# Will this change to a Trainium2 kernel pass its check?

The kernel runs 3 model parts in a row (dino, conformer, roberta) on the 8 cores of one Trainium2 chip. It is written with Tile and Bass and kept as a source tree under src/, which a build step joins into one file. The check builds it, runs it in the instruction-level simulator with the race detector on, and compares the outputs with a reference. The source before the change passes.

## The change

~~~diff
--- a/src/common/constants.py
+++ b/src/common/constants.py
@@ -17,8 +17,10 @@
             self.eps[value] = tile([P, 1], F32, f"eps{len(self.eps)}")
             nc.vector.memset(self.eps[value][:], value)
         self.minus_half = tile([P, 1], F32, "minus_half")
+        self.half = tile([P, P], BF16, "half")
     def more(self):
         self.nc.gpsimd.memset(self.minus_half[:], -0.5)
+        self.nc.gpsimd.tensor_scalar(self.half[:], self.ident_f[:], 0.5, None, ALU.mult)
 def diagonal(nc, ap, base=0, pattern=None):
     nc.gpsimd.affine_select(
         out=ap, in_=ap, compare_op=ALU.not_equal, fill=1.0, base=base, pattern=pattern or [[-1, P]], channel_multiplier=1
--- a/src/roberta/attention.py
+++ b/src/roberta/attention.py
@@ -134,19 +134,17 @@
             bias = k.params.qkv("b_v", self.layer, s=2 * g + j)
             scale_shift(k.nc, self.mixT[X][:, 2 * g + j, :], ps[:, j, :], None, bias, on_act)
         k.release(ps)
+    def o_residual(self, X, ch):
+        k, sums = self.k, self.sums[X]
+        self.ps["o", X, ch] = k.bank([P, 512])
+        sums.begin(ch, self.ps["o", X, ch])
+        k.last_pe = sums.add_rows(ch, k.const.half, k.res[0, X])
     def o_mm(self, X, ch, g):
-        k, sums = self.k, self.sums[X]
-        if g == 0:
-            self.ps["o", X, ch] = k.bank([P, 512])
-            sums.begin(ch, self.ps["o", X, ch])
-        mix, w_o = lambda kk: self.mixT[X][:, kk, :], lambda kk, cols: k.o(self.layer, kk, cols)
-        k.last_pe = sums.add(ch, mix, w_o, range(2 * g, 2 * g + 2), last=g == 1)
+        mix, w_o = lambda kk: self.mixT[X][:, kk, :], lambda kk, cols: self.k.o(self.layer, kk, cols)
+        self.k.last_pe = self.sums[X].add(ch, mix, w_o, range(2 * g, 2 * g + 2), last=g == 1)
     def o_send(self, X, ch, on_act=True):
         k, ps = self.k, self.ps["o", X, ch]
         copy(k.nc, k.u[0, X][:, col(ch)], ps[:], on_act)
         k.release(ps)
         send(k, 0, X, ch, k.u[0, X])
-    def with_residual(self, X, ch):
-        res = self.k.res[0, X][:, col(ch)]
-        add(self.k.nc, res, res, self.k.u[0, X][:, col(ch)])
 
--- a/src/roberta/config.py
+++ b/src/roberta/config.py
@@ -11,7 +11,7 @@
 VP = 66
 EPS = 1e-5
 COLS = [(0, 512), (512, 512), (512, 384), (896, 128), (0, 384), (384, 640)]
-LAST_PART = 5
+LAST_PARTS = 4, 5
 def col(ch):
     first, n = COLS[ch]
     return slice(first, first + n)
--- a/src/roberta/layer.py
+++ b/src/roberta/layer.py
@@ -12,7 +12,7 @@
         for row in ((0, 0), (1, 0), (0, 1), (1, 1), (0, 2), (1, 2)):
             k.params.broadcast_rows(*row)
         add(k.nc, k.scratch[:], k.scratch[:], k.scratch[:], k.nc.gpsimd)
-    steps("RB0 RB1 rA aB0 aB1 gB nB0 nB1" if layer == 0 else "w14 RB0 RB1 rA aB0 aB1 gB@p nB0 nB1")
+    steps("rA aB0 aB1 gB nB0 nB1" if layer == 0 else "w14 rA aB0 aB1 gB@p nB0 nB1")
     steps("DNA0 DNA1 tB0 eB0 eB1 eB2 eB3 tB1 tB2 eB4 eB5 eB6 eB7 DNA2")
     ffn.up(1, range(0, 2))
     steps("DNA3 fuA0 fuA1 w12 rB" if layer == 0 else "DNA3 fuA0 fuA1 rB")
@@ -27,7 +27,7 @@
     steps("exp dnB0 dnB1 dnB2 dnB3 fuB0 ftA0 feA0 feA1 feA2 feA3 ftA1 ftA2 feA4@a feA5@a feA6@a feA7@a dnB20 dnB21 dnB22 dnB23 fuB2")
     steps("dnB30 dnB31 dnB32 dnB33")
 def _ffn_last(k, steps):
-    steps("RB0 RB1 rA aB0 aB1 gB@p nB0 nB1")
+    steps("rA aB0 aB1 gB@p nB0 nB1")
     steps("dnA0 dnA1 dnA2 dnA3 fuA0 tB0 eB0 eB1 eB2 eB3 tB1 tB2 eB4 eB5 eB6 eB7")
     steps("dnA10 dnA11 dnA12 dnA13 fuA1 rB faA0 faA1 fgA@p")
     finish_a(k, steps.norm(1, 0))
--- a/src/roberta/norm.py
+++ b/src/roberta/norm.py
@@ -16,8 +16,8 @@
     def sum(self, ch):
         k = self.k
         r = receive(k, self.site, self.X, ch)
-        own = k.u[1, self.X] if self.site else k.res[0, self.X]
-        add(k.nc, self.z[:, col(ch)], own[:, col(ch)], r[:, col(ch)])
+        u = k.u[self.site, self.X]
+        add(k.nc, self.z[:, col(ch)], u[:, col(ch)], r[:, col(ch)])
     def count(self, ch):
         self.moments.count(self.z[:, col(ch)])
     def aggregate(self, on_pool=False):
--- a/src/roberta/plan.py
+++ b/src/roberta/plan.py
@@ -3,7 +3,7 @@
 from src.common.names import P
 from src.common.program import Layer
 from src.common.stream import Load, k_tiles
-from src.roberta.config import D, DL, F, KD, LAST_PART, NL, TEXTS
+from src.roberta.config import D, DL, F, KD, NL, TEXTS
 SLAB = 8192
 STAGES = ("roberta.first", "roberta.rest")
 REGIONS = rows(
@@ -30,7 +30,7 @@
 ARRIVALS = [(site, half, ch) for site in range(2) for half in range(2) for ch in range(2)] + [(1, 1, 3)]
 DONES = [(half, ch) for half in range(2) for ch in range(2)] + [(1, 3)]
 ROWS = [(0, 0), (1, 4), (1, 5)]
-ROW_SEMS = [("rows", X, ch, text) for X, ch in ROWS for text in (range(TEXTS) if ch == LAST_PART else (None,))]
+ROW_SEMS = [("rows", X, ch, text) for X, ch in ROWS for text in (range(TEXTS) if X else (None,))]
 BLOCK = Block(*ARRIVALS, *DONES, *ROW_SEMS, "rows_sent")
 RING = [(f"roberta.slabs{j}", i * SLAB) for j, n in enumerate((4, 6, 4)) for i in range(n)]
 USES = {"w_k": 64, "w_q": 64, "w_v": 16, "w_o": 16, "w_up": 64, "w_down": 16}
--- a/src/roberta/steps.py
+++ b/src/roberta/steps.py
@@ -50,7 +50,7 @@
             "D": lambda: att.divide(X, n),
             "xT": lambda: att.mix_T(X, n),
             "xc": lambda: att.mix_T_evac(X, n, on_act),
-            "R": lambda: att.with_residual(X, n),
+            "R": lambda: att.o_residual(X, n),
             "O": lambda: att.o_mm(X, n // 10, n % 10),
             "u": lambda: att.o_send(X, n, on_act),
             "up": lambda: ffn.up_first(X),
@@ -74,18 +74,18 @@
 FIRST = """
     TA0 cA0@a kA0 kA1 TA1 cA1 columns kA2 kA3 KeA0@a KeA1 qA0 qA1 TB0 cB0 TB1 cB1@a qA2 qA3 QeA0@a QeA1
     kB0 kB1 kB2 kB3 KeB0@a KeB1 qB0 qB1 qB2 qB3 QeB1@a QeB0@a SA1 MA1 SA0 VA0 VB0 VA1 VB1 VB2 mTA1 MA0 mTA0 mcA0 SB0 MB0
-    STA0 PA0 mcA1@a VB3 VA2 VA3 VeA@a STA1 PA1 SB1 VeB PVA0 DA0 mTB0 mcB0 rsA PVA1 xTA0 xcA0@a STB0 PB0 DA1
-    xTA1 xcA1 OA10 OA11 uA1@a OA0 OA1 uA0@a MB1 mTB1 mcB1 PVB0 STB1 PB1 DB0 xTB0 xcB0@a RA1 RA0 rsB aA1 z2 PVB1 DB1
-    z2 w14 normcolumns z1 xTB1 xcB1@a OB10 OB11 uB1@a OB0 OB1 uB0@a gelu aA0 gA nA0 tA0 nA1 tA1 eA4@a tA2 eA0 eA6
+    STA0 PA0 mcA1@a VB3 VA2 VA3 VeA@a STA1 PA1 SB1 VeB PVA0 DA0 mTB0 mcB0 rsA PVA1 xTA0 xcA0@a STB0 PB0 RA1 DA1
+    xTA1 xcA1 RA0 OA10 OA11 uA1@a OA0 OA1 uA0@a MB1 mTB1 mcB1 PVB0 STB1 PB1 DB0 xTB0 xcB0@a rsB aA1 z2 PVB1 DB1
+    RB1 z1 w14 normcolumns z1 xTB1 xcB1@a OB10 OB11 uB1@a RB0 OB0 OB1 uB0@a gelu aA0 gA nA0 tA0 nA1 tA1 eA4@a tA2 eA0 eA6
     eA1 eA7 eA2 eA3 upA eA5@a yA0 yA1 yA2 geA4 geA5 geA6 geA0 geA1 geA7 yA3 geA12 geA8 geA9 geA2 geA3 geA13
     geA10 geA14 geA15 geA11
 """
 ATTENTION = """
     fuB3 VA0 QA2 {after_B} QA0 KA2 VA1 KA0 VA2 QA1 KA1 QA3 QeA0@a faB0 faB2 faB3 fgB@p fnB0 ftB0 fnB1 VA3 ftB1 feB4@a
     KA3 ftB2 frB@p feB5@a KeA1@a feB0 feB1 VB0 feB2 feB3 feB6 feB7 KB2 KB3 VeA KB0 KB1 QeA1 KeB1 VB1 SA1 KeA0@a
-    KeB0@a MA1 SA0 MA0 VB2 QB0 QB1 QeB0@a VB3 VeB@a mTA1 mTA0 mcA0 mcA1@a SB0 MB0 STA0 PA0 STA1 PA1 QB2 mTB0
-    mcB0 PVA0 DA0 QB3 QeB1@a PVA1 DA1 xTA0 xcA0@a STB0 PB0 SB1 xTA1 xcA1 OA0 OA1 uA0@a OA10 OA11 uA1@a MB1
-    mTB1 mcB1 PVB0 DB0 STB1 PB1 RA0 RA1 aA0 {after_A} z1 xTB0 xcB0@a z1 PVB1 DB1 {warm} xTB1 xcB1@a z1 aA1 gA@p nA0 nA1
+    KeB0@a MA1 SA0 MA0 VB2 RA0 QB0 QB1 QeB0@a VB3 VeB@a mTA1 mTA0 mcA0 mcA1@a SB0 MB0 STA0 PA0 STA1 PA1 QB2 mTB0
+    mcB0 PVA0 DA0 QB3 QeB1@a PVA1 DA1 xTA0 xcA0@a STB0 PB0 SB1 xTA1 xcA1 OA0 RA1 OA1 uA0@a OA10 OA11 uA1@a MB1
+    mTB1 mcB1 PVB0 DB0 STB1 PB1 aA0 {after_A} RB1 xTB0 xcB0@a z1 PVB1 DB1 {warm} xTB1 xcB1@a RB0 aA1 gA@p nA0 nA1
     OB10 OB11 uB1@a gelu OB0 OB1 tA0 tA1 tA2 eA0 uB0 eA1 eA6 eA2 eA7 eA4@a eA5@a eA3 upA yA0 geA0 geA1 geA2 geA3
     yA1 geA4 yA2 geA8 geA9 geA5 geA10 yA3 geA11 geA6 geA7 geA12 geA13 geA14 geA15
 """
--- a/src/roberta/traffic.py
+++ b/src/roberta/traffic.py
@@ -1,5 +1,5 @@
 from src.common.names import BF16, ENG, P
-from src.roberta.config import D, LAST_PART, TEXTS, col
+from src.roberta.config import D, LAST_PARTS, TEXTS, col
 from src.roberta.plan import BLOCK, ROWS
 def open_block(k):
     k.recv = [k.at("recv").tile([P, D], BF16, name=f"recv{i}") for i in range(4)]
@@ -25,19 +25,16 @@
         return y[first : first + 64, cols]
     def src(rank):
         return k.fin[X][64 * (rank % 2) : 64 * (rank % 2 + 1), cols]
-    sem = lambda rank: ("rows", X, ch, rank // 2 if ch == LAST_PART else None)
+    sem = lambda rank: ("rows", X, ch, rank // 2 if X else None)
     k.y.send(sem, "rows_sent", (rows, src), landing=ROWS.index((X, ch)))
     k.ex.leaves("rows_sent", k.fin[X][:, cols])
 def finish(k):
     half_a = lambda y: y.rearrange("(t h p) d -> h p t d", t=TEXTS, h=2)[0]
     k.y.landed((("rows", 0, 0, None), 0, half_a))
     k.y.store(half_a)
-    first_part = lambda y: y.rearrange("(t h p) d -> h p t d", t=TEXTS, h=2)[1][:, :, col(LAST_PART - 1)]
-    of_text = lambda t: lambda y: y[256 * t + P : 256 * t + 2 * P, col(LAST_PART)]
-    k.y.landed(
-        (("rows", 1, LAST_PART - 1, None), 1, first_part), *((("rows", 1, LAST_PART, t), 2, of_text(t)) for t in range(TEXTS))
-    )
-    k.y.store(first_part, landing=1, queue=ENG.Activation)
-    for t in range(TEXTS):
-        k.y.store(of_text(t), landing=2, queue=ENG.Activation if t == TEXTS - 1 else ENG.SP)
+    of_text = lambda t, ch: lambda y: y[256 * t + P : 256 * t + 2 * P, col(ch)]
+    parts = [(t, ch, ROWS.index((1, ch))) for ch in LAST_PARTS for t in range(TEXTS)]
+    k.y.landed(*((("rows", 1, ch, t), landing, of_text(t, ch)) for t, ch, landing in parts))
+    for ch, texts, queue in ((4, range(TEXTS), ENG.Activation), (5, (0, 2), ENG.SP), (5, (1, 3), ENG.Activation)):
+        k.y.store(*(of_text(t, ch) for t in texts), landing=ROWS.index((1, ch)), queue=queue)
 
~~~

## Review

The change moves the residual into the o-projection's PSUM sum through a bfloat16 0.5 diagonal. How does the attention code take its banks, and which sums object does it use?

~~~text
$ cat -n src/roberta/attention.py | sed -n '1,75p'
1	import concourse.bass as bass
2	from src.common.elementwise import add, multiply
3	from src.common.matmul import Sums, accumulate, side_by_side
4	from src.common.names import ACTF, BF16, F32, P
5	from src.common.softmax import highest
6	from src.common.turn import copy, repeat, scale_shift
7	from src.roberta.config import COLS, DH, DL, H, KD, KO, T, VP, col, half
8	from src.roberta.traffic import send
9	class Attention:
10	    def __init__(self, k, layer):
11	        self.k, self.layer = k, layer
12	        self.qT = k.at("acts").tile([P, 4, T], BF16, name="qT")
13	        self.kT = k.at("acts").tile([P, 4, T], BF16, name="kT")
14	        self.v = k.v_tiles[layer % 2]
15	        self.ps, self.mT, self.pT, self.mix, self.mixT = {}, {}, {}, {}, {}
16	        self.sums = [Sums(k.nc, COLS) for _ in range(2)]
17	    def index(self, X, on_act):
18	        if self.layer:
19	            return X
20	        own = self.k.program.index("scalar" if on_act else "vector")
21	        return own.other if X else own.side
22	    def tokens(self, X, on_act):
23	        return half(X) if self.layer else bass.ds(self.index(X, on_act) * P, P)
24	    def v_mm(self, X, kks=range(KD)):
25	        k = self.k
26	        if kks[0] == 0:
27	            self.ps["v", X] = k.bank([P, DL])
28	        x, w = lambda kk: k.x_T[:, kk, half(X)], lambda kk: k.qkv(self.layer, "w_v", kk, slice(0, DL))
29	        k.last_pe = accumulate(k.nc, self.ps["v", X][:], x, w, kks, first=kks[0] == 0, last=kks[-1] == KD - 1)
30	    def v_evac(self, X, on_act):
31	        ps, X = self.ps["v", X], self.index(X, on_act)
32	        v = self.v[:, X : X + 1] if self.layer else self.v[:, bass.ds(X, 1)]
33	        dst = v[:, :, :, 0:DH].rearrange("p o h e -> p (o h) e")
34	        copy(self.k.nc, dst, ps[:].rearrange("p (h e) -> p h e", h=H), on_act)
35	        self.k.release(ps)
36	    def chunk(self, name, kk, c):
37	        return self.k.qkv(self.layer, name, kk, slice(P * c, P * (c + 1)))
38	    def qk_mm(self, name, X, chunks=range(4)):
39	        k = self.k
40	        for c in chunks:
41	            g, i = divmod(c, 2)
42	            if i == 0:
43	                self.ps[name, X, g] = k.bank([P, 2, P])
44	            ps = self.ps[name, X, g]
45	            w, x = lambda kk: self.chunk(name, kk, c), lambda kk: k.x_T[:, kk, half(X)]
46	            k.last_pe = accumulate(k.nc, ps[:, i, :], w, x, range(KD))
47	    def qk_piece(self, name, X, q):
48	        k = self.k
49	        if q == 0:
50	            for g in range(2):
51	                self.ps[name, X, g] = k.bank([P, 2, P])
52	        slots = [self.ps[name, X, g][:, i, :] for g in range(2) for i in range(2)]
53	        for kk in (2 * q, 2 * q + 1):
54	            w, x = lambda kk, c: self.chunk(name, kk, c), lambda kk: k.x_T[:, kk, half(X)]
55	            k.last_pe = side_by_side(k.nc, slots, 2, w, x, kk, range(KD))
56	    def qk_evac(self, name, X, g, on_act):
57	        k, ps = self.k, self.ps[name, X, g]
58	        dst, bias = (self.qT, "b_q") if name == "w_q" else (self.kT, "b_k")
59	        cs, qkv, tokens = slice(2 * g, 2 * g + 2), k.params.qkv, self.tokens(X, on_act)
60	        if on_act:
61	            for i in range(2):
62	                c = 2 * g + i
63	                scale_shift(k.nc, dst[:, c, tokens], ps[:, i, :], None, qkv(bias, self.layer, s=c), on_act)
64	        else:
65	            both = repeat(qkv.cols[:, cs, qkv.at[bias] + self.layer], P)
66	            add(k.nc, dst[:, cs, tokens], ps[:], both)
67	        k.release(ps)
68	    def scores(self, X, g):
69	        k = self.k
70	        s = self.ps["s", X, g] = k.bank([P, 2, 2, T], n=2)
71	        for pair in range(2):
72	            for par in range(2):
73	                rows = slice(64 * par, 64 * (par + 1))
74	                c = 2 * g + pair
75	                k.mm(s[:, par, pair, :], self.qT[rows, c, half(X)], self.kT[rows, c, :], True, True)
~~~

Attention lines 3 and 16 take Sums from src/common/matmul.py, and the diff moves the bank opening from g == 0 into o_residual. How do Sums.begin, add and add_rows set start and stop flags?

~~~text
$ cat -n src/common/matmul.py | sed -n '1,40p'
1	from src.common.names import P
2	def accumulate(nc, out, lhs, rhs, ks, first=True, last=True, **how):
3	    for k in ks:
4	        mm = nc.tensor.matmul(out, lhs(k), rhs(k), start=first and k == ks[0], stop=last and k == ks[-1], **how)
5	    return mm
6	def side_by_side(nc, slots, per_bank, lhs, rhs, k, ks):
7	    for j, slot in enumerate(slots):
8	        mm = nc.tensor.matmul(
9	            slot, lhs(k, j), rhs(k), start=k == ks[0] and j % per_bank == 0, stop=k == ks[-1], skip_group_check=True
10	        )
11	    return mm
12	def one_by_one(nc, slots, lhs, rhs, ks):
13	    for j, slot in enumerate(slots):
14	        mm = accumulate(nc, slot, lambda k: lhs(k, j), rhs, ks)
15	    return mm
16	def bank_slices(tiles, n, per):
17	    out = []
18	    for t in tiles:
19	        for bank in range(t.shape[1] // 512):
20	            out += [t[:, bank * 512 + i * n : bank * 512 + (i + 1) * n] for i in range(per)]
21	    return out
22	def warm(nc, const, acc, n):
23	    for _ in range(n):
24	        mm = nc.tensor.matmul(acc, const.zeros[:, 0:P], const.zeros[:], start=True, stop=True)
25	    return mm
26	class Sums:
27	    def __init__(self, nc, groups):
28	        self.nc, self.groups, self.acc, self.empty = nc, groups, {}, set()
29	    def cols(self, i):
30	        lo, n = self.groups[i]
31	        return slice(lo, lo + n)
32	    def begin(self, i, bank):
33	        self.acc[i] = bank[:, 0 : self.groups[i][1]]
34	        self.empty.add(i)
35	    def add(self, i, lhs, rhs, ks=(0,), last=False):
36	        cols, first = self.cols(i), i in self.empty
37	        self.empty.discard(i)
38	        return accumulate(self.nc, self.acc[i], lhs, lambda k: rhs(k, cols), ks, first, last)
39	    def add_rows(self, i, scale, *tiles, last=False):
40	        return self.add(i, lambda j: scale[:], lambda j, cols: tiles[j][:, cols], range(len(tiles)), last)
~~~

The lines show Sums clearing start after add_rows. The constants gain a half tile. Where does constants.py place its tiles, and when is ident_f written relative to more?

~~~text
$ cat -n src/common/constants.py | sed -n '1,25p'
1	from src.common.names import ALU, BF16, F32, P
2	class Constants:
3	    def __init__(self, nc, region):
4	        tile = lambda shape, dtype, name: region.tile(shape, dtype, name=name)
5	        self.nc = nc
6	        self.zeros = tile([P, 512], BF16, "zeros")
7	        nc.vector.memset(self.zeros[:], 0.0)
8	        self.ident_f = tile([P, P], F32, "ident_f")
9	        self.ident = tile([P, P], BF16, "ident")
10	        nc.gpsimd.memset(self.ident_f[:], 0.0)
11	        diagonal(nc, self.ident_f[:])
12	        nc.gpsimd.tensor_copy(self.ident[:], self.ident_f[:])
13	        self.ones = tile([P, P], BF16, "ones")
14	        nc.vector.memset(self.ones[:], 1.0)
15	        self.eps = {}
16	        for value in (1e-6, 1e-5):
17	            self.eps[value] = tile([P, 1], F32, f"eps{len(self.eps)}")
18	            nc.vector.memset(self.eps[value][:], value)
19	        self.minus_half = tile([P, 1], F32, "minus_half")
20	    def more(self):
21	        self.nc.gpsimd.memset(self.minus_half[:], -0.5)
22	def diagonal(nc, ap, base=0, pattern=None):
23	    nc.gpsimd.affine_select(
24	        out=ap, in_=ap, compare_op=ALU.not_equal, fill=1.0, base=base, pattern=pattern or [[-1, P]], channel_multiplier=1
25	    )
~~~

The change also splits the row semaphores of column part 4 of half B per text. How do plan.py's lines set the row semaphores and regions?

~~~text
$ cat -n src/roberta/plan.py | sed -n '1,80p'
1	from src.common.arena import Banks, bank_rows, rows
2	from src.common.exchange import Block
3	from src.common.names import P
4	from src.common.program import Layer
5	from src.common.stream import Load, k_tiles
6	from src.roberta.config import D, DL, F, KD, LAST_PART, NL, TEXTS
7	SLAB = 8192
8	STAGES = ("roberta.first", "roberta.rest")
9	REGIONS = rows(
10	    "roberta",
11	    ("slabs0", 175936, 4 * SLAB, "conformer.mlp2", "rest"),
12	    ("slabs1", 114784, 6 * SLAB, "conformer.mlp2", "rest"),
13	    ("slabs2", 28256, 4 * SLAB, "first", "rest"),
14	    ("vectors", 2560, 1280, "conformer.mlp2", "rest"),
15	    ("xT", 3840, 8192, "first", "rest"),
16	    ("res", 12032, 6144, "first", "rest", 3),
17	    ("small", 18176, 4416, "first", "rest", 2),
18	    ("prob", 22592, 4096, "first", "rest", 2),
19	    ("sel", 26688, 1024, "first", "rest"),
20	    ("negm", 173184, 1024, "first", "rest"),
21	    ("rows", 61024, 12 * 2048, "first", "rest"),
22	    ("acts", 85600, 12288, "first", "rest"),
23	    ("recv", 97888, 8192, "first", "rest"),
24	    ("zn", 106080, 4096, "first", "rest", 2),
25	    ("z", 110176, 4096, "first", "rest", 2),
26	    ("v", 163936, 4224, "first", "rest"),
27	    ("u", 208704, 4096, "first", "rest"),
28	)
29	BANKS = bank_rows("roberta", ("any", 0, 8, "first", "rest"))
30	ARRIVALS = [(site, half, ch) for site in range(2) for half in range(2) for ch in range(2)] + [(1, 1, 3)]
31	DONES = [(half, ch) for half in range(2) for ch in range(2)] + [(1, 3)]
32	ROWS = [(0, 0), (1, 4), (1, 5)]
33	ROW_SEMS = [("rows", X, ch, text) for X, ch in ROWS for text in (range(TEXTS) if ch == LAST_PART else (None,))]
34	BLOCK = Block(*ARRIVALS, *DONES, *ROW_SEMS, "rows_sent")
35	RING = [(f"roberta.slabs{j}", i * SLAB) for j, n in enumerate((4, 6, 4)) for i in range(n)]
36	USES = {"w_k": 64, "w_q": 64, "w_v": 16, "w_o": 16, "w_up": 64, "w_down": 16}
37	class Roberta(Layer):
38	    def __init__(self, *args):
39	        super().__init__(*args, landings=len(ROWS))
40	        self.u, self.res, self.fin, self.x_ps = {}, {}, {}, {}
41	        self.banks = Banks(self.at("any"))
42	        self.bank, self.release = self.banks.take, self.banks.release
43	        self.last_pe = None
44	    def mm(self, out, lhsT, rhs, start, stop, **kwargs):
45	        self.last_pe = self.nc.tensor.matmul(out, lhsT=lhsT, rhs=rhs, start=start, stop=stop, **kwargs)
46	        return self.last_pe
47	    def transpose(self, out, in_, identity):
48	        self.last_pe = self.nc.tensor.transpose(out, in_, identity)
49	        return self.last_pe
50	    def warm_bank(self, n):
51	        ps = self.bank([P, 512])
52	        self.last_pe = self.warm(ps[:], n)
53	        self.release(ps)
54	    def burst(self, quarters, **how):
55	        self.stream.go(self.stream.amount(quarters), **how)
56	    def qkv(self, layer, name, kk, cols):
57	        return self.weight(name, layer, 0, piece=kk // 2)[:, kk, cols]
58	    def o(self, layer, kk, cols):
59	        return self.weight("w_o", layer, 0, piece=kk)[:, kk, cols]
60	    def up(self, layer, kk, c):
61	        return self.weight("w_up", layer, kk // 2, piece=kk % 2)[:, kk % 2, P * c : P * (c + 1)]
62	    def down(self, layer, kk, cols):
63	        return self.weight("w_down", layer, kk // 4, piece=kk % 4)[:, kk % 4, cols]
64	def pieces_of(k, layer, name, s):
65	    src = k.ins[name][layer, :, :]
66	    if name in ("w_o", "w_up", "w_down"):
67	        n = {"w_o": 4, "w_up": 2, "w_down": 4}[name]
68	        return k_tiles(src, 1, n * s, n)
69	    view = src.rearrange("(q p j) n -> q p (j n)", q=4, p=P)
70	    part = lambda t, q: t[:, 2 * q : 2 * q + 2, :].rearrange("p j n -> p (j n)")
71	    return [(lambda t, q=q: part(t, q), view[q, :, :]) for q in range(4)]
72	def loads(k):
73	    turn = 2
74	    for layer in range(NL):
75	        for name, slabs in (("w_k", 1), ("w_q", 1), ("w_v", 1), ("w_o", 1), ("w_up", 4), ("w_down", 4)):
76	            for s in range(slabs):
77	                shape = {"w_o": [P, 4, D], "w_up": [P, 2, F], "w_down": [P, 4, D]}.get(name, [P, KD, DL])
78	                place, pieces = RING[turn % len(RING)], pieces_of(k, layer, name, s)
79	                yield Load((name, layer, s), place, shape, pieces, uses=USES[name])
80	                turn += 1
~~~

The constants file shows the minus_half tile filled in more(), where the new half tile would be filled as well. Where in src are Constants built and more() called?

~~~text
$ grep -rnE 'Constants|\.more\(|"const|minus_half|ident_f|const\.half|const\b.*region' src
src/main.py:39:        program.const.more()
src/dino/params.py:8:    nc, ins, pool = k.nc, k.ins, k.at("const")
src/dino/params.py:37:        rows = k.at("const").tile(block.rows_shape(), BF16, name=f"{block.name}_rows")
src/dino/params.py:40:        block.make(k.at("const"))
src/dino/params.py:41:    k.bo_ls = k.at("const").tile([P, KT], F32, name="bo_ls")
src/dino/project.py:150:    k.bias_qkv = k.at("const").tile([P, 5], F32, name="bias_qkv")
src/dino/guard.py:12:    nc, pool = k.nc, k.at("const")
src/dino/guard.py:47:            self.k.nc.tensor.transpose(to, top, self.k.const.ident_f[:])
src/dino/guard.py:52:        ident = k.const.ident_f[0:H, 0:H]
src/dino/plan.py:12:    ("const", 14080, 1888, "ln1", "conformer.begin"),
src/common/norm.py:27:            return mean, root_pow(self.nc, pool, var, eps, layer.const.minus_half[:])
src/common/norm.py:39:def root_pow(nc, pool, var, eps, minus_half):
src/common/norm.py:42:    nc.gpsimd.tensor_tensor(out=rs, in0=ve, in1=minus_half, op=ALU.pow)
src/common/constants.py:2:class Constants:
src/common/constants.py:8:        self.ident_f = tile([P, P], F32, "ident_f")
src/common/constants.py:10:        nc.gpsimd.memset(self.ident_f[:], 0.0)
src/common/constants.py:11:        diagonal(nc, self.ident_f[:])
src/common/constants.py:12:        nc.gpsimd.tensor_copy(self.ident[:], self.ident_f[:])
src/common/constants.py:19:        self.minus_half = tile([P, 1], F32, "minus_half")
src/common/constants.py:21:        self.nc.gpsimd.memset(self.minus_half[:], -0.5)
src/common/program.py:2:from src.common.constants import Constants
src/common/program.py:20:        self.const = Constants(self.nc, self.arena.region("shared"))
src/conformer/params.py:30:    c.swap = c.at("const").tile([P, P], BF16, name="swap")
src/conformer/params.py:41:    out = c.at("const").tile([P, cols.shape[1]], F32, name=name)
src/conformer/params.py:45:    c.rot_twice = c.at("const").tile([P, 2, 2, 64], BF16, name="rot_twice")
src/conformer/params.py:48:    nc, pool, twice = c.nc, c.at("const"), c.rot_twice
src/conformer/traffic.py:19:        [c.at("const").tile(shape, BF16, name=f"{name}{g}") for g in range(len(HALO_TILES))] for name in ("halo_recv", "edge")
src/conformer/layer.py:60:    scale(nc, c.at("const").tile([P, 1], F32, name="scratch")[:], c.const.minus_half[:], 1.0, nc.gpsimd)
src/conformer/plan.py:15:    ("const", 10752, 3328, "dino.down", "mlp2"),
~~~

Plan line 2 takes Block from src/common/exchange.py. How does exchange.py count increments per semaphore, and how do leaves and arrives order the reads?

~~~text
$ cat -n src/common/exchange.py | sed -n '1,78p'
1	import contextlib
2	from collections import Counter, defaultdict
3	from dataclasses import dataclass
4	import concourse.bass as bass
5	from src.common.cores import ALL_ENGINES, arms, route, route_to_pair
6	from src.common.names import CORES, ENG, GROUPS
7	class Block:
8	    def __init__(self, *sems):
9	        self.sems = [*sems]
10	        assert len(set(sems)) == len(sems), "two semaphores of one name"
11	def ring_length(blocks):
12	    return max(len(a.sems) + len(b.sems) for a, b in zip(blocks, blocks[1:]))
13	PAIR = "pair"
14	@dataclass
15	class Send:
16	    to: object
17	    dst: object
18	    src: object
19	    sem: object
20	    sent: object = None
21	    mask: int | None = ALL_ENGINES
22	class Exchange:
23	    def __init__(self, tc, stack, blocks):
24	        self.tc, self.stack, self.cc, self.sems = tc, stack.enter_context(contextlib.ExitStack()), None, {}
25	        self.coming, self.going = defaultdict(Counter), defaultdict(Counter)
26	        self.blocks, self.ring = [*blocks], ring_length(blocks)
27	    def open(self, block, *shared):
28	        assert block is self.blocks.pop(0), "blocks open in the order of the plan"
29	        self.stack.close()
30	        late = {sem: self.sems[sem] for sem in (*self.coming, *self.going)}
31	        shared = [t if isinstance(t, bass.AP) else t[:] for t in shared]
32	        n = len(block.sems) if self.cc else self.ring
33	        opened = self.tc.collective(replica_groups=GROUPS, shared_outs=shared, sems=n, alternate_barrier_sems=True)
34	        self.cc = self.stack.enter_context(opened)
35	        self.sems = late | dict(zip(block.sems, self.cc.sems))
36	        assert len(self.sems) == len(late) + len(block.sems), "a name is still in use"
37	    def close(self):
38	        self.stack.close()
39	        assert not (self.coming or self.going), f"never awaited: {[*self.coming, *self.going]}"
40	    def post(self, *sends):
41	        for arm, rank in arms(self.tc, ENG.Pool):
42	            for send in sends:
43	                self._send(arm, rank, send)
44	    def _send(self, arm, rank, send):
45	        to, dst, src, sem = (each(rank) if callable(each) else each for each in (send.to, send.dst, send.src, send.sem))
46	        pid, rid, mask = route_to_pair(arm) if to is PAIR else route(arm, to, send.mask)
47	        done = {} if send.sent is None else {"local_sem": self.sems[send.sent]}
48	        self.cc.remote_dma(
49	            dst, src, remote_sem=self.sems[sem], pid=pid, routing_id=rid, dma_engine_mask=mask, **done
50	        )
51	        if arm.logical < CORES:
52	            self.coming[sem][rank ^ 1 if to is PAIR else to] += bin(mask).count("1")
53	            if send.sent is not None:
54	                self.going[send.sent][rank] += bin(mask).count("1")
55	    def expected(self, sem, rank=None):
56	        counts = self.coming.pop(sem)
57	        assert rank is not None or len({counts[r] for r in range(CORES)}) == 1, f"{sem}: {counts}"
58	        return counts[rank or 0]
59	    def arrives(self, sem, *dsts, n=None):
60	        return self.cc.wait_inc(self.sems[sem], n or self.expected(sem), acquire=list(dsts))
61	    def leaves(self, sent, *srcs, stop=False):
62	        counts = self.going.pop(sent)
63	        def wait(n):
64	            self.cc.wait_inc(self.sems[sent], n, acquire_for_writing=list(srcs), block_collective=stop)
65	        if len({counts[r] for r in range(CORES)}) == 1:
66	            return wait(counts[0])
67	        for _, rank in arms(self.tc, ENG.Pool):
68	            if counts[rank]:
69	                wait(counts[rank])
70	    def to_pair(self, sem, *copies, sent=None):
71	        by_side = lambda ap: (lambda rank: ap(rank % 2)) if callable(ap) else ap
72	        self.post(*(Send(PAIR, by_side(dst), by_side(src), sem, sent) for dst, src in copies))
73	    def swap(self, sem, *copies):
74	        self.to_pair(sem, *copies)
75	        self.arrives(sem, *(dst for dst, _ in copies))
76	    def all_to_all(self, sem, dst, src, pattern="R p (S t) -> S p R t"):
77	        inc = self.cc.remote_dma_broadcast_einops(dst, src, remote_sem=self.sems[sem], rearrange=pattern)
78	        return self.arrives(sem, dst, n=inc)
~~~

The exchange lines show counts taken from the sends per rank. Constants come from region shared, built at program.py line 20. How does main.py order more(), the stages and the roberta layers, and where is shared sized?

~~~text
$ cat -n src/main.py | sed -n '1,56p'
1	import contextlib
2	from src.common.arena import Row
3	from src.common.program import Layer, Program
4	from src.conformer import config as conformer_config, layer as conformer_stages, plan as conformer_plan
5	from src.dino import config as dino_config, layer as dino_stages, plan as dino_plan
6	from src.dino.down import LastChunk
7	from src.roberta import config as roberta_config, layer as roberta_stages, plan as roberta_plan
8	STAGES = (*dino_plan.STAGES, *conformer_plan.STAGES, *roberta_plan.STAGES)
9	PLAN = (
10	    Row("shared", 0, 2560, STAGES[0], STAGES[-1]),
11	    *dino_plan.REGIONS, *dino_plan.BANKS,
12	    *conformer_plan.REGIONS, *conformer_plan.BANKS,
13	    *roberta_plan.REGIONS, *roberta_plan.BANKS,
14	)
15	BLOCKS = (
16	    dino_plan.FIRST_BLOCK, dino_plan.SECOND_BLOCK, conformer_plan.EARLY_BLOCK, conformer_plan.LATE_BLOCK, roberta_plan.BLOCK
17	)
18	def input_shard_spec():
19	    specs = {
20	        "dino": dino_config.input_shard_spec(),
21	        "conformer": conformer_config.input_shard_spec(),
22	        "roberta": roberta_config.input_shard_spec(),
23	    }
24	    return {f"{layer}_{name}": axes for layer, spec in specs.items() for name, axes in spec.items()}
25	def tile_stack_dino_conformer_roberta_b_kernel(tc, ins, outs):
26	    with contextlib.ExitStack() as stack:
27	        program = Program(tc, ins, outs, stack, STAGES, PLAN, BLOCKS)
28	        dino = Layer(program, "dino", outs[0])
29	        conformer = conformer_plan.Conformer(program, "conformer", outs[1])
30	        roberta = roberta_plan.Roberta(program, "roberta", outs[2])
31	        dino.feed(dino_plan.loads(dino))
32	        conformer.feed(conformer_plan.loads(conformer))
33	        roberta.feed(roberta_plan.loads(roberta))
34	        got_all = dino_stages.attention(dino)
35	        dino_stages.mlp(dino, got_all)
36	        dino.enter("down")
37	        moments = conformer_stages.first_moments(conformer)
38	        down = dino_stages.down(dino, moments.count)
39	        program.const.more()
40	        conformer_stages.prefetch(conformer, after=dino.last_hidden)
41	        with tc.manual_schedule():
42	            conformer_stages.mlp_1(
43	                conformer, dino.rows[:, 0:1024], moments, lambda bank: LastChunk(down, bank),
44	                dino_stages.shared(dino), release=lambda: dino_stages.release(dino),
45	            )
46	            conformer_stages.attention(conformer)
47	            conformer_stages.convolution(conformer)
48	            conformer_stages.mlp_2(conformer, ahead=lambda after: roberta_stages.prefetch(roberta, after))
49	        roberta_stages.begin(roberta, conformer.x_next, conformer.x_there)
50	        with tc.manual_schedule():
51	            roberta_stages.layers(
52	                roberta, beside=lambda: conformer_stages.release(conformer),
53	                stores=lambda: (dino.y.store_halves(), conformer.y.store_halves()),
54	            )
55	        roberta_stages.finish(roberta)
56	        program.exchange.close()
~~~

Region shared has 2560 bytes; 1024+512+256+256+64+32 = 2144 are used, so 256 more gives 2400. Another candidate hazard is PSUM bank occupancy: the plan gives region any 8 banks, through Banks of src/common/arena.py. How does Banks choose and order banks, and what does it do about release, held banks and reorder?

~~~text
$ cat -n src/common/arena.py | sed -n '78,90p'
78	    def take(self, shape, dtype=F32, n=1):
79	        starts = [b for b in self.free if n == 1 or (b % 2 == 0 and b + 1 in self.free)]
80	        first = min(starts, key=lambda b: max(self.free.index(b + i) for i in range(n)))
81	        for i in range(n):
82	            self.free.remove(first + i)
83	        t = self.region.tile(shape, dtype, name=f"b{first}", at=first * BANK)
84	        self.held[id(t)] = (t, range(first, first + n))
85	        return t
86	    def release(self, t):
87	        self.free.extend(self.held.pop(id(t))[1])
88	    def reorder(self):
89	        ((_, (held,)),) = self.held.values()
90	        self.free.sort(key=lambda b: (b // 2 != held // 2, b))
~~~

Exchange lines 11 to 12 and 32 to 33 size the semaphore ring by adjacent blocks, and BLOCK grows from 21 to 24 names. How are the other blocks in the conformer and dino plans made up?

~~~text
$ grep -rnE 'Block\(|_SEMS|ARRIVALS|DONES|HALO|TURNS = |SENDS|alloc_semaphore|program\.semaphore|\.semaphore\(' src
src/dino/plan.py:34:FIRST_BLOCK = Block(*(f"h{c}" for c in range(NC)), "mixA", "mixB")
src/dino/plan.py:35:SECOND_BLOCK = Block(*(f"h2{g}" for g in range(G)), *(f"hid{c}" for c in range(NFC)), "x2", "hand", "hand_sent")
src/dino/plan.py:36:LAST_SEMS = "last", "y", "y_sent"
src/common/sync.py:12:        self.sem, self.n = program.semaphore(name), 0
src/common/program.py:24:            self.sems[name] = self.tc.alloc_semaphore(name)
src/roberta/plan.py:30:ARRIVALS = [(site, half, ch) for site in range(2) for half in range(2) for ch in range(2)] + [(1, 1, 3)]
src/roberta/plan.py:31:DONES = [(half, ch) for half in range(2) for ch in range(2)] + [(1, 3)]
src/roberta/plan.py:33:ROW_SEMS = [("rows", X, ch, text) for X, ch in ROWS for text in (range(TEXTS) if ch == LAST_PART else (None,))]
src/roberta/plan.py:34:BLOCK = Block(*ARRIVALS, *DONES, *ROW_SEMS, "rows_sent")
src/conformer/traffic.py:3:from src.conformer.config import D, HALO, HALO_TILES, NT, QUERY_STEPS, SLOTS
src/conformer/traffic.py:17:    shape = [P, 2, HALO_TILES[0][1], HALO]
src/conformer/traffic.py:19:        [c.at("const").tile(shape, BF16, name=f"{name}{g}") for g in range(len(HALO_TILES))] for name in ("halo_recv", "edge")
src/conformer/traffic.py:40:    recv, (lo, hi) = c.halo_recv[group], HALO_TILES[group]
src/conformer/traffic.py:41:    zero = c.const.zeros[:, 0 : (hi - lo) * HALO].rearrange("p (a b) -> p a b", b=HALO)
src/conformer/config.py:8:HALO = TAPS // 2
src/conformer/config.py:12:HALO_TILES = ((0, 2), (2, 4), (4, 6), (6, 8))
src/conformer/plan.py:7:from src.conformer.config import D, HALO_TILES, NT, OUT_GROUPS, QUERY_STEPS
src/conformer/plan.py:8:from src.dino.plan import LAST_SEMS
src/conformer/plan.py:38:EARLY_BLOCK = Block(
src/conformer/plan.py:39:    *_mlp("f1"), *(f"q{i}" for i in range(len(QUERY_STEPS))), "k", "v", *(f"mix{s}" for s in range(1, CORES)), *LAST_SEMS
src/conformer/plan.py:41:LATE_BLOCK = Block(
src/conformer/plan.py:42:    *_mlp("f2"), *(f"halo{g}" for g in range(len(HALO_TILES))), *(f"next{i}" for i in range(len(OUT_GROUPS))),
src/conformer/conv.py:7:from src.conformer.config import COLS, HALO, HALO_TILES, NT, TAPS
src/conformer/conv.py:29:        shifted_multiply(nc, u[:, m, HALO : HALO + P], dst[2 + i], c.vec("b_pw1", m), th[:, i, :])
src/conformer/conv.py:30:    (lo, hi), edge = HALO_TILES[q], c.edges[q]
src/conformer/conv.py:31:    copy(nc, edge[:, 0, :, :], u[:, lo:hi, HALO : 2 * HALO])
src/conformer/conv.py:32:    copy(nc, edge[:, 1, :, :], u[:, lo:hi, P : P + HALO])
src/conformer/conv.py:35:    lo, hi = HALO_TILES[group]
src/conformer/conv.py:37:    copy(c.nc, u[:, lo:hi, 0:HALO], recv[:, 0, :, :], on_act)
src/conformer/conv.py:38:    return copy(c.nc, u[:, lo:hi, P + HALO : P + 2 * HALO], recv[:, 1, :, :], on_act)
src/conformer/conv.py:48:    u = c.ph.tile([P, NT, P + 2 * HALO], BF16, name="u")
~~~

The grep pointed to conformer/plan.py lines 38 to 42. How many names do EARLY_BLOCK and LATE_BLOCK hold beside the new 24?

~~~text
$ cat -n src/conformer/plan.py | sed -n '1,60p'
1	import concourse.bass as bass
2	from src.common.arena import bank_rows, rows
3	from src.common.exchange import Block
4	from src.common.names import CORES, F32, P
5	from src.common.program import Layer
6	from src.common.stream import Load, k_tiles
7	from src.conformer.config import D, HALO_TILES, NT, OUT_GROUPS, QUERY_STEPS
8	from src.dino.plan import LAST_SEMS
9	TILE = 2 * D
10	WEIGHT = NT * TILE
11	STAGES = ("conformer.begin", "conformer.mlp1", "conformer.attention", "conformer.conv", "conformer.mlp2")
12	REGIONS = rows(
13	    "conformer",
14	    ("recv", 2560, 8192, "dino.down", "attention"),
15	    ("const", 10752, 3328, "dino.down", "mlp2"),
16	    ("keep", 15968, 6 * TILE, "mlp1", "mlp2"),
17	    ("up", 28256, WEIGHT, "dino.down", "mlp2"),
18	    ("down", 44640, WEIGHT, "dino.down", "mlp2"),
19	    ("vectors", 61024, 4096, "dino.down", "mlp2"),
20	    ("part", 65120, 3 * TILE, "dino.down", "mlp2"),
21	    ("mlp1", 81248, 14336, "mlp1", "mlp1"),
22	    ("attention", 72032, 32256, "attention", "attention"),
23	    ("conv", 72032, 8320, "conv", "conv"),
24	    ("mlp2", 72032, 18432, "mlp2", "mlp2"),
25	    ("h", 106592, 4 * TILE, "dino.down", "mlp2"),
26	    ("k", 114784, WEIGHT, "dino.down", "conv"),
27	    ("q", 131168, WEIGHT, "dino.down", "conv"),
28	    ("v", 147552, WEIGHT, "dino.down", "conv"),
29	    ("work", 163936, 5152, "dino.down", "mlp2", 3),
30	    ("hid0", 169088, TILE, "begin", "mlp1"),
31	    ("handover.x", 169088, 2 * TILE, "conv", "roberta.first"),
32	    ("pick", 173728, 1792, "dino.down", "mlp2"),
33	    ("o", 175936, WEIGHT, "mlp1", "attention"),
34	    ("diag", 192320, 9 * TILE, "mlp1", "conv"),
35	)
36	def _mlp(name):
37	    return [*(f"{name}_{what}" for what in ("h1", "h2", "h3", "p", "p10", "p11", "sent"))]
38	EARLY_BLOCK = Block(
39	    *_mlp("f1"), *(f"q{i}" for i in range(len(QUERY_STEPS))), "k", "v", *(f"mix{s}" for s in range(1, CORES)), *LAST_SEMS
40	)
41	LATE_BLOCK = Block(
42	    *_mlp("f2"), *(f"halo{g}" for g in range(len(HALO_TILES))), *(f"next{i}" for i in range(len(OUT_GROUPS))),
43	    "out", "out_sent",
44	)
45	BANKS = bank_rows(
46	    "conformer", ("one", 0, 4, "begin", "mlp2", 4), ("up0", 4, 2, "begin", "begin"), ("two", 4, 4, "mlp1", "mlp2", 2)
47	)
48	class Conformer(Layer):
49	    def psum1(self, name, dtype=F32):
50	        return self.at("one").tile([P, 512 if dtype == F32 else 1024], dtype, name=name, tag="one")
51	    def psum2(self, name):
52	        return self.at("two").tile([P, 1024], F32, name=name, tag="two")
53	    def w(self, name, k, cols):
54	        return self.weight(name, k // 2)[:, k % 2, cols]
55	    def vec(self, name, i=0, n=1):
56	        return next(block for block in self.columns if name in block.names)(name, i, n)
57	def up_of(w, key):
58	    for k in range(NT):
59	        yield Load((key, k), ("conformer.up", k * TILE), [P, D], [(lambda t: t[:], w[k * P : (k + 1) * P, :])])
60	def loads(c):
~~~

The numeric names in the block comprehensions still matter. What values do TEXTS, CORES, QUERY_STEPS and OUT_GROUPS have in src, and where do other tensor_scalar calls stand?

~~~text
$ grep -rnE '^(TEXTS|NL|CORES|QUERY_STEPS|OUT_GROUPS|NC|NFC|G|NT)\b|TEXTS =|NFC =|NC =|QUERY_STEPS =|OUT_GROUPS =|tensor_scalar\(' src
src/dino/config.py:3:NT = T // P
src/dino/config.py:13:G = 2
src/dino/config.py:23:NC = len(CHUNKS)
src/dino/config.py:31:NFC = FH // FC
src/dino/guard.py:53:        nc.vector.tensor_scalar(spread, ident, high[:, 0:1], high[:, 1:2], ALU.mult, ALU.mult)
src/dino/guard.py:60:        nc.vector.tensor_scalar(out=k.safe[:, 0:H], in0=self.products, scalar1=SAFE_NORMS, scalar2=None, op0=ALU.is_le)
src/dino/guard.py:117:            nc.vector.tensor_scalar(out=unsafe, in0=safe, scalar1=-times, scalar2=times, op0=ALU.mult, op1=ALU.add)
src/common/sync.py:2:SYNC = mybir.DependencyInfo(mybir.DependencyClass.Sync, mybir.DependencyReason.DATA)
src/common/turn.py:14:        return nc.vector.tensor_scalar(out, src, shift, None, ALU.add)
src/common/turn.py:15:    return nc.vector.tensor_scalar(out, src, gain, shift, ALU.mult, ALU.add)
src/common/norm.py:41:    nc.vector.tensor_scalar(ve, var, eps, None, ALU.add)
src/common/norm.py:52:    nc.vector.tensor_scalar(v, var, eps, RSQRT_SIGMA, ALU.add, ALU.mult)
src/common/norm.py:53:    nc.vector.tensor_scalar(y0, v.bitcast(I32), -0.5, RSQRT_MAGIC, ALU.mult, ALU.add)
src/common/norm.py:60:    return nc.vector.tensor_scalar(out=out, in0=x, scalar1=mean, scalar2=rstd, op0=ALU.subtract, op1=ALU.mult)
src/common/names.py:10:CORES = 8
src/common/elementwise.py:17:    return (engine or nc.vector).tensor_scalar(out, a, factor, None, ALU.mult)
src/roberta/config.py:2:NL = 3
src/roberta/config.py:3:TEXTS = 4
src/conformer/config.py:3:NT = D // P
src/conformer/config.py:13:OUT_GROUPS = ((0, 512), (512, 512))
src/conformer/config.py:14:QUERY_STEPS = ((0,), (1,), (2,), (3, 4), (5, 6, 7))
src/conformer/conv.py:26:    nc.vector.tensor_scalar(th[:], th[:], 1.0, None, ALU.add)
~~~

EARLY_BLOCK has 7+5+2+7+3 = 24 names, LATE_BLOCK 7+4+2+2 = 15, so 15+24 = 39 equals EARLY plus LATE and the ring stays at 39. A possible new hazard is that the block's three added slots are those of LAST_SEMS, the last names of EARLY_BLOCK. main.py line 44 passes dino's release. Does dino await y and y_sent before roberta's block opens?

~~~text
$ cat -n src/dino/layer.py | sed -n '15,49p'
15	    k.rows, pool = k.arena.region("handover.rows").tile([P, D], BF16, name="rows"), k.at("tail")
16	    k.tail = pool.tile([P, D], BF16, name="tail")
17	    k.rows_pair, k.tail_pair = (pairs_of_runs(k, t) for t in (k.rows, k.tail[TAIL_ROWS]))
18	    k.staged, k.staged_tail = (pool.tile([P, DH], BF16, name=n) for n in ("staged", "staged_tail"))
19	    k.ex.open(SECOND_BLOCK, k.h2all, k.hid_got, k.x2h, k.rows, k.tail, *k.y.landings)
20	def mlp(k, got_all):
21	    k.enter("oproj")
22	    k.issue_to("w_up", 3, depth=lambda i: 2 if i < 3 * PIECES else 4, after=got_all)
23	    mlp_tiles(k)
24	    def after_wo():
25	        k.enter("gate_up")
26	        k.issue_to("w_down", 2, 0, depth=4)
27	    with k.tc.manual_schedule(engines={ENG.PE, ENG.Activation, ENG.DVE, ENG.SP}):
28	        oproj_ln2_gate_up(k, after_wo)
29	        for f in range(SPLIT, FT):
30	            i = 2 * (f % 4)
31	            accs = [any_bank(k, b) for b in (i, i + 1)]
32	            gate_up_tile(k, f, [0, 1, 2, 3], k.at("gate"), accs)
33	            if f % FPC == FPC - 1:
34	                send_hidden(k, f + 1 - FPC, f + 1)
35	            if f == FT - 2:
36	                make_residual(k)
37	            if f == SPLIT:
38	                k.issue_to("w_down", 3, 1)
39	                send_residual(k)
40	def down(k, count):
41	    with k.tc.manual_schedule(engines={ENG.PE}):
42	        return mlp_down(k, count)
43	def shared(k):
44	    cols = slice(RUNS[1][0], D)
45	    return k.rows[:, cols], k.tail[:, cols], *k.y.landings
46	def release(k):
47	    k.ex.leaves("hand_sent", k.staged[:], k.staged_tail[:], stop=True)
48	    k.ex.leaves("y_sent", k.rows[:], k.tail[:], k.staged[:], k.staged_tail[:], stop=True)
49	    k.y.landed(("y", 0, whole))
~~~

The remaining lines favour order: dino/layer.py line 49 announces y. Does the changed kernel pass the check?

## Verdict

1. The change sums 0.5*res into both pair partials through PSUM, so the two halves restore one residual. Sums sets start on add_rows and stop at g == 1.
2. Space: shared holds 1024+512+256+256+64+32 = 2144 bytes; 256 more gives 2400 of 2560 (main.py 10). elementwise.py 17 has the same tensor_scalar form.
3. Banks: O banks open earlier. Stepping ATTENTION through Banks.take from reorder finds an even pair for each n=2 take; in FIRST at most three pairs are blocked. The new residual steps follow their res writers in the step strings.
4. res: its reads move earlier, so its three-slot turn loses no reader.
5. Rows: per-text names match between send_rows, ROW_SEMS and landed; expected counts come from the sends.
6. Weightiest: BLOCK grows from 21 to 24 names. EARLY 24 plus LATE 15 is 39, and 15+24 is 39, so the ring stays. The added slots likely reuse last, y and y_sent. dino/layer.py 48-49 announces y and y_sent, through main.py 44 before begin opens roberta's block. Open: unequal y counts by core, likely handled in arms. Store timing and tolerance were not read further. Outcome: passes.

Forecast: passes.

## The check

~~~text
tile_stack_dino_conformer_roberta_b.py: 49 modules, 3542 lines
Relative error of output 0 in the simulator: 2.994e-03
Relative error of output 1 in the simulator: 4.722e-03
Relative error of output 2 in the simulator: 7.183e-03
1 passed
~~~

## What the pass rests on

The changed kernel passed, with relative error 7.183e-03 on output 2. The change adds per-text waits in finish on the landings, each with an acquired part. Where in tile.py is wait_inc defined, and where does its docstring list the instructions that wait besides readers of the acquired buffers?

~~~text
$ grep -rnE 'def wait_inc|acquire_for_writing|``acquire``|acquire=' lib/concourse/tile.py
(library or docs, not printed)
~~~

The grep pointed to wait_inc at line 727 of tile.py. Which later accesses wait for an announced arrival there, and would a store from a landing outside the acquired part go ahead of it?

~~~text
$ cat -n lib/concourse/tile.py | sed -n '727,806p'
(library or docs, not printed)
~~~

Docstring lines 739 to 760 of tile.py show that what a core reads from or writes to an acquired buffer later on is held until the arrivals, and that totals on one slot can differ between the arms of tc.If, tc.Switch or tc.SwitchCoreId, which settles the open count of y. Where in the library does remote_wait_inc state how a dma_start follows a marker that executes nothing?

~~~text
$ grep -rnE 'data_deps_only|def remote_wait_inc|ordered behind a Pool wait|behind a marker' lib/concourse
(library or docs, not printed)
~~~

The library grep pointed to bass.py line 848 for remote_wait_inc. A break that takes the acquired part of column part 4 away must leave no other wait on its store. Which instructions do the lines there name as waiting for the arrivals?

~~~text
$ cat -n lib/concourse/bass.py | sed -n '845,920p'
(library or docs, not printed)
~~~

The bass.py lines named no further waiting instruction, so whether a store follows markers in other ways is not shown; tile.py lines 739 to 754 say that a later read or write of an acquired buffer on the same core is held until the arrivals, and that a marker on a block's own semaphore (not a kept one) and without block_collective executes nothing itself. If the ch 4 waits acquire landing 2 in place of landing 1, what does the check report?

The change splits the wait for column part 4 of half B into four per-text waits, each acquiring its own rows of landing 1, which the Activation-queue stores then read. The patch leaves every count, semaphore and announcement alone and only makes the ch 4 waits name landing 2, which those stores never touch. With nothing ordering the store behind the peers' row sends, the store likely reads landing 1 while those sends write it, and the race detector should report a RaceCondition on that DRAM tensor.

~~~diff
--- a/src/roberta/traffic.py
+++ b/src/roberta/traffic.py
@@ -34,7 +34,7 @@
     k.y.store(half_a)
     of_text = lambda t, ch: lambda y: y[256 * t + P : 256 * t + 2 * P, col(ch)]
     parts = [(t, ch, ROWS.index((1, ch))) for ch in LAST_PARTS for t in range(TEXTS)]
-    k.y.landed(*((("rows", 1, ch, t), landing, of_text(t, ch)) for t, ch, landing in parts))
+    k.y.landed(*((("rows", 1, ch, t), ROWS.index((1, 5)), of_text(t, ch)) for t, ch, _ in parts))
     for ch, texts, queue in ((4, range(TEXTS), ENG.Activation), (5, (0, 2), ENG.SP), (5, (1, 3), ENG.Activation)):
         k.y.store(*(of_text(t, ch) for t in texts), landing=ROWS.index((1, ch)), queue=queue)
 
~~~

Likely a data race: a RaceCondition on roberta_landing1 between a peer's remote row write and the store of column part 4 on core 0.

~~~text
tile_stack_dino_conformer_roberta_b.py: 49 modules, 3542 lines
E   concourse.bass_interp.WorkerFailure: Worker process crashed during simulation: 1 (exit code 1)
E   Worker 1 raised bass_rust.NonfiniteError: roberta_landing1 has 49152 nan elements, 100%
E   caused by RuntimeError: in instruction I-24621: OpDebugInfo(OpDebugInfoData { op_name: None, tensorizer_id: None, filename: Some("tile_stack_dino_conformer_roberta_b.py"), lineno: Some(387), bass_funcname: Some("common_rows__Rows.store"), kernel_name: Some("test_tile_stack_dino_conformer_roberta_b:timed_kernel"), 
1 failed
~~~

## Why

In the changed src/roberta/traffic.py, each wait for column part 4 of half B in finish acquires its text's rows of roberta_landing1, and the stores of that part on the Activation queue read those rows. The broken run kept the semaphores, counts and stores but named landing 2 in these waits; core 0 then failed in Rows.store, which bears out the acquire. Neither run isolates the residual in PSUM or the split of the waits by text.

The expected RaceCondition did not come: the check reported a NonfiniteError, with all 49152 elements of roberta_landing1 that were read NaN.

In these runs, storing column part 4 held where its waits acquired the landing that was read, and failed where they named another landing.

Read before the verdict: src/roberta/attention.py:1-75, src/common/matmul.py:1-40, src/common/constants.py:1-25, src/roberta/plan.py:1-80, src/common/exchange.py:1-78, src/main.py:1-56, src/common/arena.py:78-90, src/conformer/plan.py:1-60, src/dino/layer.py:15-49.
